# Will this change to a Trainium2 kernel pass its check?

The kernel runs 3 model parts in a row (beit, qwen317, starcoder3) on the 8 cores of one Trainium2 chip. It is written with Tile and Bass and kept as a source tree under src/, which a build step joins into one file. The check builds it, runs it in the instruction-level simulator with the race detector on, and compares the outputs with a reference. The source before the change passes.

## The change

~~~diff
--- a/src/beit/ln.py
+++ b/src/beit/ln.py
@@ -1,5 +1,5 @@
 from src.common.arena import narrow16
-from src.common.evac import by_act, by_dve
+from src.common.evac import by_act
 from src.common.stream import landed
 from src.common.types import AF, OP
 def stats(k, m):
@@ -10,7 +10,7 @@
     nc.vector.bn_stats(t.bst[:, m % 2, 1], t.bx[:, m, 512:]).then_inc(s.bs, 1)
     nc.vector.wait_ge(s.bs, m + 1)
     nc.vector.bn_aggr(t.bmv[:, m], t.bst[:, m % 2]).then_inc(s.bm, 1)
-    nc.scalar.wait_ge(s.cd, 5)
+    nc.scalar.wait_ge(s.cd, 6)
     nc.scalar.wait_ge(s.bm, m + 1)
     nc.scalar.activation(rs, t.bmv[:, m, 1:2], AF.Ln, bias=t.eps[:, 0:1], scale=1.0).then_inc(s.br, 1)
     nc.scalar.wait_ge(s.br, 2 * m + 1)
@@ -29,6 +29,5 @@
     for j in range(8):
         last = nc.tensor.transpose(bank[:, j * 128:j * 128 + 128], t.bxn[:, m % 2, j::8], t.ident[:])
     last.then_inc(s.pn, 1)
-    copy = by_act if m % 2 else by_dve
-    copy(k, t.bh0[:, :, m * 128:m * 128 + 128], bank.rearrange("p (j q) -> p j q", j=8), (s.pn, n + 1), s.fn[n % 4])
+    by_act(k, t.bh0[:, :, m * 128:m * 128 + 128], bank.rearrange("p (j q) -> p j q", j=8), (s.pn, n + 1), s.fn[n % 4])
 
--- a/src/beit/plan.py
+++ b/src/beit/plan.py
@@ -10,9 +10,11 @@
            ("bst", [128, 2, 2, 6], F32), ("bmv", [128, 5, 2], F32), ("brs", [128, 5], F32), ("brow", [1, 512], BF)),
     *stack(arena.BEIT_W, 0, 3, ("bqkv_w", [128, 3, 8, 128], BF), ("bo_w", [128, 1024], BF), ("bup_w", [128, 8, 512], BF), ("bdown_w", [128, 4, 1024], BF)),
     *stack(arena.ACTS, 0, 0, ("bx", [128, 5, 1024], BF), ("bh0", [128, 8, 640], BF), ("bxn", [128, 2, 1024], BF)),
-    *stack(arena.ACTS, 1, 3, ("bgot", [128, 5, 1024], BF), ("bhall", [128, 640, 8], BF)),
+    *stack(arena.ACTS, 1, 4, ("bgot", [128, 5, 1024], BF)),
+    *stack(arena.ACTS + 10_240, 1, 3, ("bhall", [128, 640, 8], BF)),
     *stack(arena.ACTS + 20_480, 1, 1, ("bpts", [128, 2, 640], BF), ("bmix", [128, 128], BF)),
-    *stack(arena.ACTS + 24_576, 0, 3, ("bpart", [128, 5, 1024], BF), ("bxt", [128, 80, 8], F32), ("bhs", [128, 80, 8], BF)),
+    *stack(arena.ACTS + 24_576, 0, 3, ("bpart", [128, 5, 1024], BF)),
+    *stack(arena.ACTS + 34_816, 0, 4, ("bxt", [128, 80, 8], F32), ("bhs", [128, 80, 8], BF)),
     *stack(arena.ACTS + 38_656, 0, 1, ("bqkv", [128, 5, 384], BF), ("bqkt", [128, 2, 640], BF), ("bpos", [128, 2, 1152], BF), ("bp", [128, 2, 2, 640], BF)),
     *stack(arena.ACTS + 38_656, 2, 3, ("bhr", [128, 2, 512], BF), ("bhidt", [128, 2, 512], BF)),
     *stack(arena.ACTS + 54_784, 0, 0, ("bxr", [80, 1024], BF), ("bbias", [1, 384], BF), ("bbiasf", [128, 384], F32)),
--- a/src/beit/qkv.py
+++ b/src/beit/qkv.py
@@ -4,36 +4,35 @@
 from src.common.evac import by_act
 from src.common.matmul import accumulate, flip
 from src.common.stream import landed
-from src.common.types import OP
+from src.common.types import AF, OP
 VEC, VEC2 = 16 * 5, 16 * 17
-ORDER = "T0 T1 B0 Q0 T2 Q1 F0 T3 Q2 F1 T4 Q3 F2 Q4 F3 F4".split()
+ORDER = "S0 S1 X0 B0 T0 S2 X1 T1 Q0 S3 X2 T2 Q1 F0 S4 X3 T3 Q2 F1 X4 T4 Q3 F2 Q4 F3 F4".split()
 def run(k, at):
-    nc, s = k.nc, k.s
-    slot = {(g[0], int(g[1])): at.n + i for i, g in enumerate(ORDER)}
+    nc, s, t = k.nc, k.s, k.t
+    groups = [g for g in ORDER if g[0] in "BTQF"]
+    slot = {(g[0], int(g[1])): at.n + i for i, g in enumerate(groups)}
     nc.vector.wait_ge(s.vec, VEC)
-    nc.vector.tensor_copy(k.t.bvecf[:, :16], k.t.bvec[:, :16]).then_inc(s.cd, 1)
-    ln.stats(k, 0)
-    ln.stats(k, 1)
+    nc.vector.tensor_copy(t.bvecf[:, :16], t.bvec[:, :16]).then_inc(s.cd, 1)
     for g in ORDER:
         kind, m = g[0], int(g[1])
-        n = slot[kind, m]
-        if kind == "T":
+        if kind == "S":
+            ln.stats(k, m)
+        elif kind == "X":
             ln.scale(k, m, slot)
-            ln.turn(k, m, n)
-            if m + 2 < 5:
-                ln.stats(k, m + 2)
+        elif kind == "T":
+            ln.turn(k, m, slot["T", m])
         elif kind == "B":
-            fold_norm(k, n)
+            fold_norm(k, slot["B", 0])
         elif kind == "Q":
-            product(k, m, n, slot["T", m], slot["B", 0])
+            product(k, m, slot["Q", m], slot["T", m], slot["B", 0])
         else:
-            turn_heads(k, m, n, slot["Q", m])
-    return at._replace(n=at.n + len(ORDER)), [slot["F", m] for m in range(5)]
+            turn_heads(k, m, slot["F", m], slot["Q", m])
+    return at._replace(n=at.n + len(groups)), [slot["F", m] for m in range(5)]
 def vectors(k):
     nc, s, t = k.nc, k.s, k.t
     nc.vector.wait_ge(s.vec2, VEC2)
     nc.vector.tensor_copy(t.bvecf[:, 16:], t.bvec[:, 16:]).then_inc(s.cd, 1)
-    nc.vector.wait_ge(s.cd, 8)
+    nc.vector.wait_ge(s.cd, 10)
     nc.vector.tensor_tensor(t.lsbo[:], vec(k, "ls_a"), vec(k, "b_o"), op=OP.mult).then_inc(s.cd, 1)
     nc.vector.tensor_tensor(t.lsbd[:], vec(k, "ls_m"), vec(k, "b_down"), op=OP.mult).then_inc(s.cd, 1)
 def fold_norm(k, n):
@@ -47,15 +46,18 @@
     accumulate(k, bank, lambda j: bias[:, j:j + 1].to_broadcast([128, 128]), lambda j: t.bqkv_w[:, :, j, :], 8, t.bbias[:]).then_inc(s.pn, 1)
     nc.vector.wait_ge(s.pn, n + 1)
     nc.vector.tensor_copy(t.bbiasf[:], bank).then_inc(s.fn[n % 4], 1)
-    nc.vector.wait_ge(s.cd, 6)
-    for j in range(8):
-        last = nc.vector.tensor_scalar(t.bqkv_w[:, :, j, :], t.bqkv_w[:, :, j, :], vec(k, "g_a")[:, j:j + 1], None, op0=OP.mult)
-    last.then_inc(s.cd, 1)
+    for eng, half in ((nc.vector, range(5)), (nc.scalar, range(5, 8))):
+        eng.wait_ge(s.pn, n + 1)
+        eng.wait_ge(s.cd, 7)
+        for j in half:
+            w, g = t.bqkv_w[:, :, j, :], vec(k, "g_a")[:, j:j + 1]
+            last = nc.vector.tensor_scalar(w, w, g, None, op0=OP.mult) if eng is nc.vector else nc.scalar.activation(w, w, AF.Copy, scale=g)
+        last.then_inc(s.cd, 1)
 def product(k, m, n, turned, bias):
     nc, s, t = k.nc, k.s, k.t
     nc.tensor.wait_ge(s.fn[n % 4], n // 4)
     nc.tensor.wait_ge(s.fn[turned % 4], turned // 4 + 1)
-    nc.tensor.wait_ge(s.cd, 7)
+    nc.tensor.wait_ge(s.cd, 9)
     bank = narrow(k, n)[:, :384]
     accumulate(k, bank, lambda j: t.bh0[:, j, m * 128:m * 128 + 128], lambda j: t.bqkv_w[:, :, j, :], 8).then_inc(s.pn, 1)
     nc.vector.wait_ge(s.pn, n + 1)
--- a/src/beit/residual.py
+++ b/src/beit/residual.py
@@ -15,7 +15,7 @@
             last = nc.tensor.matmul(bank[:, :, j], t.bxr[:, j::8], t.ident[:80, a:b], start=True, stop=True)
         last.then_inc(s.pn, 1)
         nc.vector.wait_ge(s.pn, n + 1)
-        nc.vector.wait_ge(s.cd, 9)
+        nc.vector.wait_ge(s.cd, 11)
         nc.vector.tensor_tensor(t.bxt[:, a:b, :], bank, long(t.lsbo[:], b - a), op=OP.add).then_inc(s.fn[n % 4], 1)
     for n in (at.n, at.n + 1):
         nc.vector.wait_ge(s.fn[n % 4], n // 4 + 1)
--- a/src/common/consts.py
+++ b/src/common/consts.py
@@ -3,8 +3,7 @@
 ROWS = stack(
     0, 0, 9, ("ident", [128, 128], BF), ("flip", [128, 128], BF), ("mask", [128, 128], BF), ("sel", [128, 16], BF),
     ("ones", [128, 128], F32), ("one", [1, 128], BF), ("eps", [128, 2], F32),
-)
-END = 1920
+) + stack(13_824, 0, 9, ("zeros", [128, 512], BF))
 def build(k):
     nc, s, t = k.nc, k.s, k.t
     for i, (m, value, pattern, base, op, fill) in enumerate((
@@ -17,6 +16,7 @@
         nc.gpsimd.affine_select(
             out=m[:], in_=m[:], pattern=pattern, base=base, channel_multiplier=1, compare_op=op, fill=fill,
         ).then_inc(s.cp, 1)
+    nc.vector.memset(t.zeros[:], 0.0).then_inc(s.cd, 1)
     nc.vector.memset(t.ones[:], 1.0).then_inc(s.cd, 1)
     nc.vector.memset(t.one[:], 1.0).then_inc(s.cd, 1)
     nc.vector.memset(t.eps[:, 0:1], 1e-6).then_inc(s.cd, 1)
--- /dev/null
+++ b/src/common/warm.py
@@ -0,0 +1,7 @@
+from src.common.arena import narrow
+def warm(k, n, count):
+    nc, s = k.nc, k.s
+    nc.tensor.wait_ge(s.fn[n % 4], n // 4)
+    for _ in range(count):
+        nc.tensor.matmul(narrow(k, n), k.t.ident[:], k.t.zeros[:], start=True, stop=True)
+
--- a/src/qwen317/plan.py
+++ b/src/qwen317/plan.py
@@ -11,23 +11,28 @@
     *stack(arena.QWEN_W + 24_576, 0, 5, ("qgu_w", [128, 2, 16, 768], BF), ("qdown_w", [128, 6, 2048], BF)),
     *stack(A + 62_720, 0, 4, ("qcg", [128, 2, 3, 128], F32), ("qsg", [128, 2, 3, 128], F32), ("qcs", [128, 2, 2, 64], BF), ("qg", [128, 2, 128], BF)),
     *stack(A + 42_752, 3, 5, ("qhall", [128, 256, 16], BF)),
-    *stack(A, 4, 5, ("qgot", [128, 2, 2048], BF), ("qpart", [128, 2, 2048], BF), ("qx", [128, 32, 16], F32)),
+    *stack(A + 10_240, 4, 5, ("qgot", [128, 2, 2048], BF), ("qx", [128, 32, 16], F32)),
+    *stack(A + 24_576, 4, 5, ("qpart", [128, 2, 2048], BF)),
     *stack(A + 50_944, 3, 5, ("qhs", [128, 32, 16], BF)),
-    *stack(A + 18_432, 4, 4, ("qn", [128, 2, 3, 128], F32), ("qsw", [128, 2, 3, 128], F32), ("qrot", [128, 2, 384], BF), ("qkt", [128, 3, 256], BF),
+    *stack(arena.BEIT_W, 4, 4, ("qn", [128, 2, 3, 128], F32), ("qsw", [128, 2, 3, 128], F32), ("qrot", [128, 2, 384], BF), ("qkt", [128, 3, 256], BF),
            ("qval", [128, 2, 128], BF), ("qp", [128, 4, 256], BF), ("qpts", [128, 512], BF), ("qmix", [128, 2, 256], BF)),
-    *stack(A + 18_432, 5, 5, ("qact", [128, 2, 768], F32), ("qhr", [128, 2, 768], BF), ("qhidt", [128, 2, 768], BF)),
+    *stack(A, 5, 5, ("qact", [128, 2, 768], F32), ("qhr", [128, 2, 768], BF)),
+    *stack(A + 20_480, 5, 5, ("qhidt", [128, 2, 768], BF)),
 ]
-def loads(k):
+def loads(k, part, gate=None):
     ins, t = k.ins, k.t
-    for n, a, b in (("q", 0, 256), ("k", 256, 384), ("v", 384, 512)):
+    if part == 0:
+        for n, a, b in (("q", 0, 256), ("k", 256, 384), ("v", 384, 512)):
+            for h in range(2):
+                yield f"qw{n}{h}", t.qqkv_w[:, 8 * h:8 * h + 8, a:b], by_features(ins[f"qwen317_w_{n}"])[:, h], gate
+        yield "qo_w", t.qo_w[:], by_rows(ins["qwen317_w_o"]), gate
+    if part < 2:
+        n = ("gate", "up")[part]
         for h in range(2):
-            yield f"qw{n}{h}", t.qqkv_w[:, 8 * h:8 * h + 8, a:b], by_features(ins[f"qwen317_w_{n}"])[:, h], None
-    yield "qo_w", t.qo_w[:], by_rows(ins["qwen317_w_o"]), None
-    for i, n in enumerate(("gate", "up")):
+            yield f"qw{n}{h}", t.qgu_w[:, part, 8 * h:8 * h + 8, :], by_features(ins[f"qwen317_w_{n}"])[:, h], gate
+    else:
         for h in range(2):
-            yield f"qw{n}{h}", t.qgu_w[:, i, 8 * h:8 * h + 8, :], by_features(ins[f"qwen317_w_{n}"])[:, h], None
-    for h in range(2):
-        yield f"qdown{h}", t.qdown_w[:, 3 * h:3 * h + 3, :], by_rows(ins["qwen317_w_down"])[:, 3 * h:3 * h + 3], None
+            yield f"qdown{h}", t.qdown_w[:, 3 * h:3 * h + 3, :], by_rows(ins["qwen317_w_down"])[:, 3 * h:3 * h + 3], gate
 def small(k, eng):
     ins, t, sem = k.ins, k.t, k.s.vec2
     for i, n in enumerate(("cos", "sin")):
--- a/src/qwen317/qkv.py
+++ b/src/qwen317/qkv.py
@@ -26,7 +26,7 @@
     nc.scalar.wait_ge(s.ra, ra + 2)
     nc.scalar.activation(ms, ms, AF.Exp, scale=-0.5).then_inc(s.ra, 1)
     nc.vector.wait_ge(s.ra, ra + 3)
-    nc.vector.wait_ge(s.cd, 11)
+    nc.vector.wait_ge(s.cd, 13)
     nc.vector.tensor_tensor(v, qk, ms.unsqueeze(2).to_broadcast([128, 3, 128]), op=OP.mult).then_inc(s.fw[w % 2], 1)
     nc.vector.wait_ge(s.fw[w % 2], 2 * (w // 2) + 2)
     nc.vector.tensor_tensor(sw[:, :, :64], v[:, :, 64:], t.qsg[:, m, :, :64], op=OP.mult)
--- a/src/schedule.py
+++ b/src/schedule.py
@@ -3,6 +3,7 @@
 from src.common import arena, consts, exchange, norm, sems, stream, vectors
 from src.common.rows import rows
 from src.common.types import At, BF, F32
+from src.common.warm import warm
 from src.qwen317 import attention as q_attn, mlp as q_mlp, plan as qwen, qkv as q_qkv, tables, tokens as q_tok
 from src.starcoder3 import mlp as s_mlp, plan as star, tokens as s_tok
 def run(tc, ins, outs):
@@ -12,7 +13,6 @@
         t = arena.place(nc, base, consts.ROWS + beit.ROWS + qwen.ROWS + star.ROWS)
         k = SimpleNamespace(tc=tc, nc=nc, ins=ins, outs=outs, s=sems.take(tc), t=t, psum=psum, load={})
         k.y = [nc.dram_tensor(f"y{i}", [n, d], BF) for i, (n, d) in enumerate(((640, 1024), (256, 2048), (128, 3072), (128, 3072)))]
-        k.pid = nc.sync.partition_id()
         tensors = lambda names: [getattr(t, n)[:] for n in names] + [psum[:, :]]
         with tc.tile_critical(name="first", done={(k.s.end[0], 4): tensors(n for n in vars(t) if n not in star.LATE), (k.s.got[8], 16): [k.y[0][:, :]], (k.s.got[17], 16): [k.y[1][:, :]]}):
             at = section(k)
@@ -35,14 +35,19 @@
         nc.scalar.dma_start(t.bbias[:, i * 128:i * 128 + 128], k.ins[f"beit_b_{n}"][:].unsqueeze(0)).then_inc(s.vec, 16)
     norm.table(k)
     consts.build(k)
+    nc.tensor.wait_ge(s.cp, 2)
+    nc.tensor.wait_ge(s.cd, 6)
+    warm(k, 0, 14)
     vectors.load(k, nc.gpsimd, s.vec2, t.bvec[:, 16:], [f"beit_{n}" for n in beit.VECTORS[2:]])
     nc.gpsimd.dma_start(t.brow[:], k.ins["beit_b_up"][:].unsqueeze(0)).then_inc(s.vec2, 16)
     vectors.load(k, nc.gpsimd, s.vec2, t.qvec, qwen.VECTORS)
     qwen.small(k, nc.gpsimd)
     nc.gpsimd.dma_start(t.srow[:], k.ins["starcoder3_b_up"][:].unsqueeze(0)).then_inc(s.vec2, 16)
+    k.pid = nc.sync.partition_id()
     stream.issue(k, beit.loads(k, 1))
-    stream.issue(k, qwen.loads(k))
-    nc.tensor.wait_ge(s.cp, 2)
+    stream.issue(k, qwen.loads(k, 0))
+    stream.issue(k, qwen.loads(k, 1, (s.got[3], 16)))
+    stream.issue(k, qwen.loads(k, 2, (s.got[7], 16)))
 def section(k):
     nc, s, t = k.nc, k.s, k.t
     begin(k)
@@ -54,14 +59,15 @@
     nc.gpsimd.wait_ge(s.credit[0], 16)
     b_attn.ready(k, turned)
     at = b_attn.run(k, at, (3, 4, 0, 1, 2), {3: (0, (3,)), 4: (1, (4,)), 2: (2, (0, 1, 2))})
+    at = b_mlp.enter(k, at, (0, 1), 3, (3, 4))
     tables.build(k)
-    at = b_mlp.enter(k, at, (0, 1), 3, (3, 4))
-    at = b_mlp.enter(k, at, (2,), 4, (0, 1, 2))
+    warm(k, at.n, 20)
     nc.tensor.wait_ge(s.vec2, b_qkv.VEC2)
     made = {}
-    for i, (m, x) in enumerate(((3, 3), (4, 3))):
+    for m in (3, 4):
         made[m] = at.n
-        at = b_mlp.up(k, at, m, x)
+        at = b_mlp.up(k, at, m, 3)
+    at = b_mlp.enter(k, at, (2,), 4, (0, 1, 2))
     at = b_mlp.down(k, at, 3, 0, made[3], [0])
     at = b_mlp.down(k, at, 4, 1, made[4], [1])
     b_mlp.send(k, 5, (3, 4), (at.w - 2, at.w - 1))
@@ -71,23 +77,26 @@
     at = b_mlp.down(k, at, 0, 2, made[0], [2])
     first = at.w - 1
     y_last = t.by[:, 48:, :]
+    norm.table(k)
     at = b_mlp.leave(k, at, 5, (3, 4))
-    norm.table(k)
     at = q_tok.arrive(k, at, 7, y_last)
     made[2] = at.n
     at = b_mlp.up(k, at, 2, 4)
     at = b_mlp.down(k, at, 1, 3, made[1], [2])
     at = b_mlp.down(k, at, 2, 4, made[2], [2])
     b_mlp.send(k, 6, (0, 1, 2), (first, at.w - 2, at.w - 1))
-    stream.issue(k, [g for g in star.loads(k, (s.pw, 2 * at.w), None, None) if g[0] in ("sup0", "sup1")])
+    exchange.grant(k, 1)
+    warm(k, at.n, 12)
+    return qwen_layer(k, at, y_last, (s.pw, 2 * at.w))
+def beit_rest(k, at):
+    nc, s, t = k.nc, k.s, k.t
     at = b_mlp.leave(k, at, 6, (0, 1, 2))
     at = rows(k, at, t.by[:], t.brows[:], (s.nd, at.dve))
     for n in (at.n - 2, at.n - 1):
         nc.gpsimd.wait_ge(s.fn[n % 4], n // 4 + 1)
     exchange.gather_rows(k, 8, k.y[0][:, :].rearrange("(m r p) f -> m r p f", m=5, r=8), t.brows[:])
-    exchange.grant(k, 1)
-    return qwen_layer(k, at, y_last)
-def qwen_layer(k, at, y):
+    return at
+def qwen_layer(k, at, y, beit_done):
     nc, s, t = k.nc, k.s, k.t
     w0 = at.w
     norm.table(k)
@@ -99,7 +108,6 @@
     for m in range(2):
         turned.append(at.n)
         at = q_qkv.rotate(k, at, m, w0 + m)
-    at = q_tok.keep(k, at, y)
     u = at.soft
     at = q_attn.score(k, at, 0, turned)
     at = q_attn.score(k, at, 1, turned)
@@ -107,19 +115,25 @@
     for m in range(2):
         at = q_attn.mix(k, at, m, u + 2 * m)
         q_attn.send(k, 9 + m, m, (at.w - 2, at.w - 1))
-    stream.issue(k, [g for g in star.loads(k, None, (s.pw, 2 * at.w), None) if g[0] in ("sup2", "sdown0")])
-    for m in range(2):
-        at = q_tok.enter(k, at, m, 9 + m, 11 + m, [7])
+    attention_done = (s.pw, 2 * at.w)
+    at = beit_rest(k, at)
+    at = q_tok.keep(k, at, y)
+    warm(k, at.n, 10)
+    at = q_tok.enter(k, at, 0, 9, 11, [7])
+    at = q_tok.enter(k, at, 1, 10, 12, [7])
+    warm(k, at.n, 10)
+    stream.issue(k, star.loads(k, 0, ((s.got[12], 16), beit_done, attention_done)))
     made = []
     for m in range(2):
         at = q_mlp.up(k, at, m, 11 + m)
         made.append(at.w - 1)
-    stream.issue(k, [g for g in star.loads(k, None, None, (s.pw, 2 * at.w)) if g[0] in ("sdown1", "sdown2")])
+    stream.issue(k, star.loads(k, 1, ((s.pw, 2 * at.w),)))
     for m in range(2):
         at = q_mlp.down(k, at, m, made[m], 9 + m)
         q_attn.send(k, 13 + m, m, (at.w - 2, at.w - 1))
     norm.table(k)
     for m in range(2):
+        warm(k, at.n, 6)
         n = at.n
         at = q_tok.leave(k, at, m, 13 + m)
         at = s_tok.arrive(k, at, m, 15 + m, n)
@@ -135,6 +149,7 @@
 def star_layer(k, at):
     nc, s, t = k.nc, k.s, k.t
     w0 = at.w
+    warm(k, at.n, 8)
     for m in range(2):
         at = s_mlp.up(k, at, m, 15 + m)
     for m in range(2):
@@ -142,6 +157,7 @@
         s_mlp.send(k, 18 + m, m, range(at.w - 3, at.w))
     for m in range(2):
         n = at.n
+        warm(k, at.n, 8)
         at = s_tok.leave(k, at, m, 18 + m)
         at = rows(k, at, t.sy[:, 16 * m:16 * m + 16, :], t.srows[:, m, :], (s.fn[n % 4], n // 4 + 1))
         for n in range(at.n - 6, at.n):
--- a/src/starcoder3/plan.py
+++ b/src/starcoder3/plan.py
@@ -5,24 +5,27 @@
 A, Q = arena.ACTS, arena.QWEN_W
 ROWS = [
     *stack(12_288, 0, 9, ("srow", [1, 768], BF)),
-    *stack(arena.BEIT_W, 4, 7, ("sup0_w", [128, 16, 768], BF)),
+    *stack(arena.BEIT_W, 5, 7, ("sup0_w", [128, 16, 768], BF)),
     *stack(Q, 5, 7, ("sup1_w", [128, 8, 768], BF), ("sdown0_w", [128, 2, 3072], BF)),
     *stack(Q + 24_576, 6, 7, ("shall", [128, 256, 24], BF), ("sdown1_w", [128, 4, 3072], BF), ("sgot", [128, 2, 3072], BF)),
-    *stack(A + 33_280, 4, 7, ("sx", [128, 32, 24], F32), ("shs", [128, 32, 24], BF), ("sy", [128, 32, 24], BF), ("shr", [128, 2, 768], BF)),
+    *stack(A + 33_280, 6, 7, ("sx", [128, 32, 24], F32), ("shs", [128, 32, 24], BF), ("sy", [128, 32, 24], BF), ("shr", [128, 2, 768], BF)),
     *stack(A, 7, 7, ("spart", [128, 2, 3072], BF), ("shidt", [128, 2, 768], BF)),
     *stack(A + 18_432, 7, 7, ("srows", [16, 2, 3072], BF)),
 ]
 LATE = ("sgot", "spart", "shidt", "srows", "sy", "shr")
-USED = (*LATE, "sx", "shall", "sup0_w", "sup1_w", "sdown0_w", "sdown1_w", "srow", "one", "ident", "sel")
-def loads(k, free_beit, free_attention, free_up):
-    up, down = by_features(k.ins["starcoder3_w_up"]), by_rows(k.ins["starcoder3_w_down"])
-    t = k.t
-    for h in range(2):
-        yield f"sup{h}", t.sup0_w[:, 8 * h:8 * h + 8, :], up[:, h], free_beit
-    yield "sup2", t.sup1_w[:], up[:, 2], free_attention
-    yield "sdown0", t.sdown0_w[:], down[:, 0:2], free_attention
-    for h in range(2):
-        yield f"sdown{h + 1}", t.sdown1_w[:, 2 * h:2 * h + 2, :], down[:, 2 * h + 2:2 * h + 4], free_up
+USED = (*LATE, "sx", "shall", "sup0_w", "sup1_w", "sdown0_w", "sdown1_w", "srow", "one", "ident", "sel", "zeros")
+def loads(k, part, gates):
+    up, down, t = by_features(k.ins["starcoder3_w_up"]), by_rows(k.ins["starcoder3_w_down"]), k.t
+    for gate in gates:
+        k.nc.sync.wait_ge(*gate)
+    if part == 0:
+        for h in range(2):
+            yield f"sup{h}", t.sup0_w[:, 8 * h:8 * h + 8, :], up[:, h], None
+        yield "sup2", t.sup1_w[:], up[:, 2], None
+        yield "sdown0", t.sdown0_w[:], down[:, 0:2], None
+    else:
+        for h in range(2):
+            yield f"sdown{h + 1}", t.sdown1_w[:, 2 * h:2 * h + 2, :], down[:, 2 * h + 2:2 * h + 4], None
 def up_weight(k, j, cols):
     return k.t.sup0_w[:, j, cols] if j < 16 else k.t.sup1_w[:, j - 16, cols]
 def down_weight(k, c, cols):
~~~

## Review

The change moves tiles in src/qwen317/plan.py, renumbers the counter cd and reorders work in src/schedule.py. In what order do lines 1 to 80 of src/schedule.py issue loads and hand-overs before the change?

~~~text
$ cat -n src/schedule.py | sed -n '1,80p'
1	from types import SimpleNamespace
2	from src.beit import attention as b_attn, mlp as b_mlp, plan as beit, qkv as b_qkv, residual as b_res
3	from src.common import arena, consts, exchange, norm, sems, stream, vectors
4	from src.common.rows import rows
5	from src.common.types import At, BF, F32
6	from src.qwen317 import attention as q_attn, mlp as q_mlp, plan as qwen, qkv as q_qkv, tables, tokens as q_tok
7	from src.starcoder3 import mlp as s_mlp, plan as star, tokens as s_tok
8	def run(tc, ins, outs):
9	    nc = tc.nc
10	    base = -(-nc.sbuf_base // 32) * 32
11	    with nc.sbuf_tensor("arena", [128, arena.SBUF // 2], BF), nc.psum_tensor("psum", [128, 4096], F32) as psum:
12	        t = arena.place(nc, base, consts.ROWS + beit.ROWS + qwen.ROWS + star.ROWS)
13	        k = SimpleNamespace(tc=tc, nc=nc, ins=ins, outs=outs, s=sems.take(tc), t=t, psum=psum, load={})
14	        k.y = [nc.dram_tensor(f"y{i}", [n, d], BF) for i, (n, d) in enumerate(((640, 1024), (256, 2048), (128, 3072), (128, 3072)))]
15	        k.pid = nc.sync.partition_id()
16	        tensors = lambda names: [getattr(t, n)[:] for n in names] + [psum[:, :]]
17	        with tc.tile_critical(name="first", done={(k.s.end[0], 4): tensors(n for n in vars(t) if n not in star.LATE), (k.s.got[8], 16): [k.y[0][:, :]], (k.s.got[17], 16): [k.y[1][:, :]]}):
18	            at = section(k)
19	            finish(k, 0)
20	        nc.sync.dma_start(outs[0][:, :], k.y[0][:, :])
21	        nc.sync.dma_start(outs[1][:, :], k.y[1][:, :])
22	        with tc.tile_critical(name="last", done={(k.s.end[1], 4): tensors(star.USED), (k.s.got[20], 16): [k.y[2][:, :]], (k.s.got[21], 16): [k.y[3][:, :]]}):
23	            star_layer(k, at)
24	            finish(k, 1)
25	        for m in range(2):
26	            nc.sync.dma_start(outs[2][128 * m:128 * m + 128, :], k.y[2 + m][:, :])
27	def finish(k, i):
28	    for eng in (k.nc.tensor, k.nc.scalar, k.nc.vector, k.nc.gpsimd):
29	        eng.drain().then_inc(k.s.end[i], 1)
30	def begin(k):
31	    nc, s, t = k.nc, k.s, k.t
32	    stream.issue(k, beit.loads(k, 0))
33	    vectors.load(k, nc.scalar, s.vec, t.bvec, [f"beit_{n}" for n in beit.VECTORS[:2]])
34	    for i, n in enumerate("qkv"):
35	        nc.scalar.dma_start(t.bbias[:, i * 128:i * 128 + 128], k.ins[f"beit_b_{n}"][:].unsqueeze(0)).then_inc(s.vec, 16)
36	    norm.table(k)
37	    consts.build(k)
38	    vectors.load(k, nc.gpsimd, s.vec2, t.bvec[:, 16:], [f"beit_{n}" for n in beit.VECTORS[2:]])
39	    nc.gpsimd.dma_start(t.brow[:], k.ins["beit_b_up"][:].unsqueeze(0)).then_inc(s.vec2, 16)
40	    vectors.load(k, nc.gpsimd, s.vec2, t.qvec, qwen.VECTORS)
41	    qwen.small(k, nc.gpsimd)
42	    nc.gpsimd.dma_start(t.srow[:], k.ins["starcoder3_b_up"][:].unsqueeze(0)).then_inc(s.vec2, 16)
43	    stream.issue(k, beit.loads(k, 1))
44	    stream.issue(k, qwen.loads(k))
45	    nc.tensor.wait_ge(s.cp, 2)
46	def section(k):
47	    nc, s, t = k.nc, k.s, k.t
48	    begin(k)
49	    at, turned = b_qkv.run(k, At())
50	    b_qkv.vectors(k)
51	    at = b_res.start(k, at)
52	    nc.gpsimd.wait_ge(s.pn, at.n)
53	    exchange.grant(k, 0)
54	    nc.gpsimd.wait_ge(s.credit[0], 16)
55	    b_attn.ready(k, turned)
56	    at = b_attn.run(k, at, (3, 4, 0, 1, 2), {3: (0, (3,)), 4: (1, (4,)), 2: (2, (0, 1, 2))})
57	    tables.build(k)
58	    at = b_mlp.enter(k, at, (0, 1), 3, (3, 4))
59	    at = b_mlp.enter(k, at, (2,), 4, (0, 1, 2))
60	    nc.tensor.wait_ge(s.vec2, b_qkv.VEC2)
61	    made = {}
62	    for i, (m, x) in enumerate(((3, 3), (4, 3))):
63	        made[m] = at.n
64	        at = b_mlp.up(k, at, m, x)
65	    at = b_mlp.down(k, at, 3, 0, made[3], [0])
66	    at = b_mlp.down(k, at, 4, 1, made[4], [1])
67	    b_mlp.send(k, 5, (3, 4), (at.w - 2, at.w - 1))
68	    for m in (0, 1):
69	        made[m] = at.n
70	        at = b_mlp.up(k, at, m, 4)
71	    at = b_mlp.down(k, at, 0, 2, made[0], [2])
72	    first = at.w - 1
73	    y_last = t.by[:, 48:, :]
74	    at = b_mlp.leave(k, at, 5, (3, 4))
75	    norm.table(k)
76	    at = q_tok.arrive(k, at, 7, y_last)
77	    made[2] = at.n
78	    at = b_mlp.up(k, at, 2, 4)
79	    at = b_mlp.down(k, at, 1, 3, made[1], [2])
80	    at = b_mlp.down(k, at, 2, 4, made[2], [2])
~~~

The lines up to 80 of src/schedule.py showed that line 15 takes pid before any load. In what order do the lines from 80 on run the second and third layers and close the kernel before the change?

~~~text
$ cat -n src/schedule.py | sed -n '81,151p'
81	    b_mlp.send(k, 6, (0, 1, 2), (first, at.w - 2, at.w - 1))
82	    stream.issue(k, [g for g in star.loads(k, (s.pw, 2 * at.w), None, None) if g[0] in ("sup0", "sup1")])
83	    at = b_mlp.leave(k, at, 6, (0, 1, 2))
84	    at = rows(k, at, t.by[:], t.brows[:], (s.nd, at.dve))
85	    for n in (at.n - 2, at.n - 1):
86	        nc.gpsimd.wait_ge(s.fn[n % 4], n // 4 + 1)
87	    exchange.gather_rows(k, 8, k.y[0][:, :].rearrange("(m r p) f -> m r p f", m=5, r=8), t.brows[:])
88	    exchange.grant(k, 1)
89	    return qwen_layer(k, at, y_last)
90	def qwen_layer(k, at, y):
91	    nc, s, t = k.nc, k.s, k.t
92	    w0 = at.w
93	    norm.table(k)
94	    for eng in (nc.scalar, nc.vector):
95	        eng.wait_ge(s.sent[6], 16)
96	    at = q_qkv.product(k, at, 0, 7)
97	    at = q_qkv.product(k, at, 1, 7)
98	    turned = []
99	    for m in range(2):
100	        turned.append(at.n)
101	        at = q_qkv.rotate(k, at, m, w0 + m)
102	    at = q_tok.keep(k, at, y)
103	    u = at.soft
104	    at = q_attn.score(k, at, 0, turned)
105	    at = q_attn.score(k, at, 1, turned)
106	    nc.gpsimd.wait_ge(s.credit[1], 16)
107	    for m in range(2):
108	        at = q_attn.mix(k, at, m, u + 2 * m)
109	        q_attn.send(k, 9 + m, m, (at.w - 2, at.w - 1))
110	    stream.issue(k, [g for g in star.loads(k, None, (s.pw, 2 * at.w), None) if g[0] in ("sup2", "sdown0")])
111	    for m in range(2):
112	        at = q_tok.enter(k, at, m, 9 + m, 11 + m, [7])
113	    made = []
114	    for m in range(2):
115	        at = q_mlp.up(k, at, m, 11 + m)
116	        made.append(at.w - 1)
117	    stream.issue(k, [g for g in star.loads(k, None, None, (s.pw, 2 * at.w)) if g[0] in ("sdown1", "sdown2")])
118	    for m in range(2):
119	        at = q_mlp.down(k, at, m, made[m], 9 + m)
120	        q_attn.send(k, 13 + m, m, (at.w - 2, at.w - 1))
121	    norm.table(k)
122	    for m in range(2):
123	        n = at.n
124	        at = q_tok.leave(k, at, m, 13 + m)
125	        at = s_tok.arrive(k, at, m, 15 + m, n)
126	    at = rows(k, at, t.qy[:], t.qrows[:], (s.nd, at.dve))
127	    for n in range(at.n - 4, at.n):
128	        nc.gpsimd.wait_ge(s.fn[n % 4], n // 4 + 1)
129	    exchange.gather_rows(k, 17, k.y[1][:, :].rearrange("(m r p) f -> m r p f", m=2, r=8), t.qrows[:])
130	    for x in range(17):
131	        nc.gpsimd.wait_ge(s.sent[x], 16)
132	    for c in range(2):
133	        nc.gpsimd.wait_ge(s.credit_sent[c], 16)
134	    return at
135	def star_layer(k, at):
136	    nc, s, t = k.nc, k.s, k.t
137	    w0 = at.w
138	    for m in range(2):
139	        at = s_mlp.up(k, at, m, 15 + m)
140	    for m in range(2):
141	        at = s_mlp.down(k, at, m, w0 + m)
142	        s_mlp.send(k, 18 + m, m, range(at.w - 3, at.w))
143	    for m in range(2):
144	        n = at.n
145	        at = s_tok.leave(k, at, m, 18 + m)
146	        at = rows(k, at, t.sy[:, 16 * m:16 * m + 16, :], t.srows[:, m, :], (s.fn[n % 4], n // 4 + 1))
147	        for n in range(at.n - 6, at.n):
148	            nc.gpsimd.wait_ge(s.fn[n % 4], n // 4 + 1)
149	        exchange.gather_rows(k, 20 + m, k.y[2 + m][:, :].rearrange("(m r p) f -> m r p f", m=1, r=8), t.srows[:, m, :])
150	    for x in range(17, 22):
151	        nc.gpsimd.wait_ge(s.sent[x], 16)
~~~

The two reads of src/schedule.py showed the old order: line 83 runs leave before grant 1 on line 88, and line 102 runs keep before attention. Hazards named: shared arena bytes, counts on cd, the sync queue behind gates, and psum banks used by warm. In src/beit/ln.py, which waits guard bst, bxn and bmv when stats and scale run in the new ORDER?

~~~text
$ cat -n src/beit/ln.py | sed -n '1,33p'
1	from src.common.arena import narrow16
2	from src.common.evac import by_act, by_dve
3	from src.common.stream import landed
4	from src.common.types import AF, OP
5	def stats(k, m):
6	    nc, s, t = k.nc, k.s, k.t
7	    rs = t.brs[:, m:m + 1]
8	    nc.vector.wait_ge(*landed(k, f"bx{m}"))
9	    nc.vector.bn_stats(t.bst[:, m % 2, 0], t.bx[:, m, :512])
10	    nc.vector.bn_stats(t.bst[:, m % 2, 1], t.bx[:, m, 512:]).then_inc(s.bs, 1)
11	    nc.vector.wait_ge(s.bs, m + 1)
12	    nc.vector.bn_aggr(t.bmv[:, m], t.bst[:, m % 2]).then_inc(s.bm, 1)
13	    nc.scalar.wait_ge(s.cd, 5)
14	    nc.scalar.wait_ge(s.bm, m + 1)
15	    nc.scalar.activation(rs, t.bmv[:, m, 1:2], AF.Ln, bias=t.eps[:, 0:1], scale=1.0).then_inc(s.br, 1)
16	    nc.scalar.wait_ge(s.br, 2 * m + 1)
17	    nc.scalar.activation(rs, rs, AF.Exp, scale=-0.5).then_inc(s.br, 1)
18	def scale(k, m, slot):
19	    nc, s, t = k.nc, k.s, k.t
20	    if m >= 2:
21	        nc.vector.wait_ge(s.pn, slot["T", m - 2] + 1)
22	    nc.vector.wait_ge(s.br, 2 * m + 2)
23	    nc.vector.tensor_scalar(t.bxn[:, m % 2], t.bx[:, m], t.bmv[:, m, 0:1], t.brs[:, m:m + 1], op0=OP.subtract, op1=OP.mult).then_inc(s.bx, 1)
24	def turn(k, m, n):
25	    nc, s, t = k.nc, k.s, k.t
26	    nc.tensor.wait_ge(s.fn[n % 4], n // 4)
27	    nc.tensor.wait_ge(s.bx, m + 1)
28	    bank = narrow16(k, n)
29	    for j in range(8):
30	        last = nc.tensor.transpose(bank[:, j * 128:j * 128 + 128], t.bxn[:, m % 2, j::8], t.ident[:])
31	    last.then_inc(s.pn, 1)
32	    copy = by_act if m % 2 else by_dve
33	    copy(k, t.bh0[:, :, m * 128:m * 128 + 128], bank.rearrange("p (j q) -> p j q", j=8), (s.pn, n + 1), s.fn[n % 4])
~~~

Lines 10 to 23 showed bxn reuse held by the pn wait on T of m - 2; in the new ORDER T0 stands before X2, so it holds. In src/beit/qkv.py, which engines evacuate Q, B and F, and who raises cd?

~~~text
$ cat -n src/beit/qkv.py | sed -n '32,70p'
32	def vectors(k):
33	    nc, s, t = k.nc, k.s, k.t
34	    nc.vector.wait_ge(s.vec2, VEC2)
35	    nc.vector.tensor_copy(t.bvecf[:, 16:], t.bvec[:, 16:]).then_inc(s.cd, 1)
36	    nc.vector.wait_ge(s.cd, 8)
37	    nc.vector.tensor_tensor(t.lsbo[:], vec(k, "ls_a"), vec(k, "b_o"), op=OP.mult).then_inc(s.cd, 1)
38	    nc.vector.tensor_tensor(t.lsbd[:], vec(k, "ls_m"), vec(k, "b_down"), op=OP.mult).then_inc(s.cd, 1)
39	def fold_norm(k, n):
40	    nc, s, t = k.nc, k.s, k.t
41	    nc.tensor.wait_ge(s.vec, VEC)
42	    for c in "qkv":
43	        nc.tensor.wait_ge(*landed(k, f"bw{c}"))
44	    nc.tensor.wait_ge(s.fn[n % 4], n // 4)
45	    bias = vec(k, "b_a", f32=False)
46	    bank = narrow(k, n)[:, :384]
47	    accumulate(k, bank, lambda j: bias[:, j:j + 1].to_broadcast([128, 128]), lambda j: t.bqkv_w[:, :, j, :], 8, t.bbias[:]).then_inc(s.pn, 1)
48	    nc.vector.wait_ge(s.pn, n + 1)
49	    nc.vector.tensor_copy(t.bbiasf[:], bank).then_inc(s.fn[n % 4], 1)
50	    nc.vector.wait_ge(s.cd, 6)
51	    for j in range(8):
52	        last = nc.vector.tensor_scalar(t.bqkv_w[:, :, j, :], t.bqkv_w[:, :, j, :], vec(k, "g_a")[:, j:j + 1], None, op0=OP.mult)
53	    last.then_inc(s.cd, 1)
54	def product(k, m, n, turned, bias):
55	    nc, s, t = k.nc, k.s, k.t
56	    nc.tensor.wait_ge(s.fn[n % 4], n // 4)
57	    nc.tensor.wait_ge(s.fn[turned % 4], turned // 4 + 1)
58	    nc.tensor.wait_ge(s.cd, 7)
59	    bank = narrow(k, n)[:, :384]
60	    accumulate(k, bank, lambda j: t.bh0[:, j, m * 128:m * 128 + 128], lambda j: t.bqkv_w[:, :, j, :], 8).then_inc(s.pn, 1)
61	    nc.vector.wait_ge(s.pn, n + 1)
62	    nc.vector.wait_ge(s.fn[bias % 4], bias // 4 + 1)
63	    nc.vector.tensor_tensor(t.bqkv[:, m, :], bank, t.bbiasf[:], op=OP.add).then_inc(s.fn[n % 4], 1)
64	def turn_heads(k, m, n, made):
65	    nc, s, t = k.nc, k.s, k.t
66	    nc.tensor.wait_ge(s.fn[made % 4], made // 4 + 1)
67	    flip(k, n, t.bqkv[:, m, :256], 2)
68	    by_act(k, t.bqkt[:, :, m * 128:m * 128 + 128], k_bank(k, n), (s.pn, n + 1), s.fn[n % 4])
69	def k_bank(k, n):
70	    return narrow(k, n)[:, :128].bitcast(k.t.ident.dtype).rearrange("p (i q) -> p i q", i=2)
~~~

Lines 48 to 68 showed DVE evacuates B and Q and ACT evacuates F; the new ACT half must finish before cd reaches 9, since the DVE copy of line 35 follows all Q evacuations, which wait on it. Which other lines of src/ use cd, cp, END or pid, so that any unshifted threshold or earlier use of pid is seen?

~~~text
$ grep -rnE 's\.cd|s\.cp\b|END|pid|zeros|LATE|consts\.' src
src/starcoder3/plan.py:15:LATE = ("sgot", "spart", "shidt", "srows", "sy", "shr")
src/starcoder3/plan.py:16:USED = (*LATE, "sx", "shall", "sup0_w", "sup1_w", "sdown0_w", "sdown1_w", "srow", "one", "ident", "sel")
src/qwen317/tables.py:12:    last.then_inc(s.cd, 1)
src/qwen317/attention.py:12:    nc.tensor.wait_ge(s.cp, 6)
src/qwen317/qkv.py:29:    nc.vector.wait_ge(s.cd, 11)
src/schedule.py:12:        t = arena.place(nc, base, consts.ROWS + beit.ROWS + qwen.ROWS + star.ROWS)
src/schedule.py:15:        k.pid = nc.sync.partition_id()
src/schedule.py:17:        with tc.tile_critical(name="first", done={(k.s.end[0], 4): tensors(n for n in vars(t) if n not in star.LATE), (k.s.got[8], 16): [k.y[0][:, :]], (k.s.got[17], 16): [k.y[1][:, :]]}):
src/schedule.py:37:    consts.build(k)
src/schedule.py:45:    nc.tensor.wait_ge(s.cp, 2)
src/common/consts.py:7:END = 1920
src/common/consts.py:15:        nc.gpsimd.memset(m[:], value).then_inc(s.cp, 1)
src/common/consts.py:16:        nc.gpsimd.wait_ge(s.cp, 2 * i + 1)
src/common/consts.py:19:        ).then_inc(s.cp, 1)
src/common/consts.py:20:    nc.vector.memset(t.ones[:], 1.0).then_inc(s.cd, 1)
src/common/consts.py:21:    nc.vector.memset(t.one[:], 1.0).then_inc(s.cd, 1)
src/common/consts.py:22:    nc.vector.memset(t.eps[:, 0:1], 1e-6).then_inc(s.cd, 1)
src/common/consts.py:23:    nc.vector.memset(t.eps[:, 1:2], 1e-5).then_inc(s.cd, 1)
src/common/consts.py:24:    nc.vector.wait_ge(s.cp, 2)
src/common/consts.py:26:        nc.vector.tensor_reduce(t.sel[:], t.ident[:].rearrange("k (r p) -> k p r", p=16), axis=AX.X, op=OP.add).then_inc(s.cd, 1)
src/beit/plan.py:31:        yield f"bxr{m}", t.bxr[16 * m:16 * m + 16, :], ins["beit_x"][bass.ds(k.pid * 16 + m * 128, 16), :], None
src/beit/ln.py:13:    nc.scalar.wait_ge(s.cd, 5)
src/beit/attention.py:12:    nc.tensor.wait_ge(s.cp, 4)
src/beit/qkv.py:14:    nc.vector.tensor_copy(k.t.bvecf[:, :16], k.t.bvec[:, :16]).then_inc(s.cd, 1)
src/beit/qkv.py:35:    nc.vector.tensor_copy(t.bvecf[:, 16:], t.bvec[:, 16:]).then_inc(s.cd, 1)
src/beit/qkv.py:36:    nc.vector.wait_ge(s.cd, 8)
src/beit/qkv.py:37:    nc.vector.tensor_tensor(t.lsbo[:], vec(k, "ls_a"), vec(k, "b_o"), op=OP.mult).then_inc(s.cd, 1)
src/beit/qkv.py:38:    nc.vector.tensor_tensor(t.lsbd[:], vec(k, "ls_m"), vec(k, "b_down"), op=OP.mult).then_inc(s.cd, 1)
src/beit/qkv.py:50:    nc.vector.wait_ge(s.cd, 6)
src/beit/qkv.py:53:    last.then_inc(s.cd, 1)
src/beit/qkv.py:58:    nc.tensor.wait_ge(s.cd, 7)
src/beit/residual.py:18:        nc.vector.wait_ge(s.cd, 9)
~~~

In the list, lines 20 to 26 of src/common/consts.py raise cd five times, six with zeros, and bvecf makes seven, so the new waits 6 and 7 fit. The list showed every cd wait of the old code: 5 on ACT, 7 on the tensor queue, and 6, 8, 9 and 11 on DVE, each shifted in the change; tables raises cd once more. In src/common/stream.py, which semaphore and queue does a load take, and is a gate waited on each group?

~~~text
$ cat -n src/common/stream.py | sed -n '1,18p'
1	from src.common.sems import LOADS
2	def issue(k, loads):
3	    nc, ring = k.nc, k.s.ld
4	    for name, dst, src, gate in loads:
5	        i = len(k.load)
6	        k.load[name] = i
7	        if gate is not None:
8	            nc.sync.wait_ge(*gate)
9	        if i >= LOADS:
10	            nc.sync.wait_ge(ring[i % LOADS], 16 * (i // LOADS))
11	        nc.sync.dma_start(dst, src).then_inc(ring[i % LOADS], 16)
12	def landed(k, name):
13	    i = k.load[name]
14	    return k.s.ld[i % LOADS], 16 * (i // LOADS + 1)
15	def by_features(w):
16	    return w.rearrange("(h p j) n -> p h j n", p=128, j=8)
17	def by_rows(w):
18	    return w.rearrange("(c p) n -> p c n", p=128)
~~~

In src/common/exchange.py, on which engine do the exchanges and grants run, and what increments got, sent, credit and credit_sent, so that grant 1 before the BEiT rest can be judged?

~~~text
$ cat -n src/common/exchange.py | sed -n '1,11p'
1	def scatter(k, x, out, in_):
2	    return k.nc.gpsimd.remote_dma_broadcast_einops(
3	        out, in_, remote_sem=k.s.got[x], local_sem=k.s.sent[x], rearrange="R (S p) m f -> S (R p) m f", sizes={"p": 16})
4	def gather(k, x, out, in_):
5	    return k.nc.gpsimd.remote_dma_broadcast_einops(
6	        out, in_, remote_sem=k.s.got[x], local_sem=k.s.sent[x], repeat="R p m f -> S p m R f")
7	def gather_rows(k, x, out, in_):
8	    return k.nc.gpsimd.remote_dma_broadcast_einops(
9	        out, in_, remote_sem=k.s.got[x], local_sem=k.s.sent[x], repeat="R (m p) f -> S m R p f", sizes={"p": 16})
10	def grant(k, c):
11	    return k.nc.gpsimd.remote_sem_update_broadcast(remote_sem=k.s.credit[c], local_sem=k.s.credit_sent[c])
~~~

Loads keep the same ring order, waiting ring turns on the sync queue, and exchanges run on the gpsimd queue with got and sent per index. One hazard is named: qpart at ACTS + 24,576 takes the bytes of bpart, whose sends 5 and 6 must have left. In src/beit/mlp.py, which bpart rows do sends 5 and 6 read, and where is sent waited?

~~~text
$ cat -n src/beit/mlp.py | sed -n '1,58p'
1	from src.beit import residual
2	from src.beit.plan import vec
3	from src.common import exchange
4	from src.common.arena import narrow, narrow16, wide
5	from src.common.evac import by_act, by_dve
6	from src.common.matmul import accumulate, flip, fold
7	from src.common.norm import layer_norm
8	from src.common.stream import landed
9	from src.common.types import AF
10	def enter(k, at, x_in, x_out, tiles):
11	    nc, s, t, n = k.nc, k.s, k.t, at.n
12	    a, b = 16 * tiles[0], 16 * tiles[-1] + 16
13	    for x in x_in:
14	        nc.tensor.wait_ge(s.got[x], 16)
15	    sums = fold(k, n, [t.bgot[:, m, :] for m in tiles], 8)
16	    at = residual.add(k, at._replace(n=n + 1), n, sums, "ls_a", a, b, t.bxt[:, a:b, :])
17	    at = layer_norm(k, at, t.bxt[:, a:b, :], vec(k, "g_m"), vec(k, "b_m"), 1024, 0, t.bhs[:, a:b, :])
18	    nc.gpsimd.wait_ge(s.nd, at.dve)
19	    exchange.gather(k, x_out, t.bhall[:, 8 * a:8 * b, :].rearrange("p (m r t) c -> p m r (t c)", r=8, t=16),
20	                    t.bhs[:, a:b, :].rearrange("p (m t) c -> p m (t c)", t=16))
21	    return residual.add_bias(k, at, a, b)
22	def up(k, at, m, x):
23	    nc, s, t, n = k.nc, k.s, k.t, at.n
24	    nc.tensor.wait_ge(s.got[x], 16)
25	    nc.tensor.wait_ge(*landed(k, "bup_w"))
26	    nc.tensor.wait_ge(s.fn[n % 4], n // 4)
27	    accumulate(k, narrow(k, n), lambda j: t.bhall[:, m * 128:m * 128 + 128, j], lambda j: t.bup_w[:, j, :], 8, t.brow[:]).then_inc(s.pn, 1)
28	    nc.scalar.wait_ge(s.pn, n + 1)
29	    nc.scalar.activation(t.bhr[:, at.hid % 2, :], narrow(k, n), AF.Gelu_apprx_tanh).then_inc(s.fn[n % 4], 1)
30	    return at._replace(n=n + 1, hid=at.hid + 1)
31	def down(k, at, m, i, made, sent):
32	    nc, s, t, n = k.nc, k.s, k.t, at.n
33	    nc.tensor.wait_ge(s.fn[made % 4], made // 4 + 1)
34	    flip(k, n, t.bhr[:, i % 2, :], 4)
35	    by_dve(k, t.bhidt[:, i % 2, :], narrow16(k, n)[:, :512], (s.pn, n + 1), s.fn[n % 4])
36	    nc.tensor.wait_ge(*landed(k, "bdown_w"))
37	    nc.tensor.wait_ge(s.fn[n % 4], n // 4 + 1)
38	    w = at.w
39	    nc.tensor.wait_ge(s.fw[w % 2], 2 * (w // 2))
40	    for h in range(2):
41	        cols = slice(h * 512, h * 512 + 512)
42	        accumulate(k, wide(k, w)[:, cols], lambda c: t.bhidt[:, i % 2, c * 128:c * 128 + 128], lambda c: t.bdown_w[:, c, cols], 4).then_inc(s.pw, 1)
43	        for x in sent:
44	            (nc.scalar if h else nc.vector).wait_ge(s.sent[x], 16)
45	        (by_act if h else by_dve)(k, t.bpart[:, m, cols], wide(k, w)[:, cols], (s.pw, 2 * w + 1 + h), s.fw[w % 2])
46	    return at._replace(n=n + 1, w=w + 1)
47	def send(k, x, tiles, ends):
48	    nc, s, t = k.nc, k.s, k.t
49	    for w in ends:
50	        nc.gpsimd.wait_ge(s.fw[w % 2], 2 * (w // 2) + 2)
51	    a, b = tiles[0], tiles[-1] + 1
52	    exchange.scatter(k, x, t.bgot[:, a:b, :], t.bpart[:, a:b, :])
53	def leave(k, at, x_in, tiles):
54	    nc, s, t, n = k.nc, k.s, k.t, at.n
55	    a, b = 16 * tiles[0], 16 * tiles[-1] + 16
56	    nc.tensor.wait_ge(s.got[x_in], 16)
57	    sums = fold(k, n, [t.bgot[:, m, :] for m in tiles], 8)
58	    return residual.add(k, at._replace(n=n + 1), n, sums, "ls_m", a, b, t.by[:, a:b, :])
~~~

Lines 22 to 52, with src/schedule.py lines 67 and 81, showed send 5 reads bpart rows 3 and 4, send 6 rows 0 to 2, and that grant 1, behind send 6 waiting on fw of the last down, follows each read of bhall by up. New qgot lies on bhall, not bgot. In src/qwen317/tokens.py, what do keep, arrive, enter and leave read, write and wait for?

~~~text
$ cat -n src/qwen317/tokens.py | sed -n '1,41p'
1	from src.common import exchange
2	from src.common.matmul import fold
3	from src.common.norm import rms_norm
4	from src.common.types import OP
5	from src.qwen317.plan import vec
6	def arrive(k, at, x, y):
7	    nc, s, t = k.nc, k.s, k.t
8	    at = rms_norm(k, at, y, vec(k, "qwen317_g_a"), 1024, 0, t.qhs[:])
9	    nc.gpsimd.wait_ge(s.nd, at.dve)
10	    exchange.gather(k, x, spread(t.qhall[:]), t.qhs[:].rearrange("p (m t) c -> p m (t c)", t=16))
11	    return at
12	def keep(k, at, y):
13	    nc, s, t = k.nc, k.s, k.t
14	    nc.vector.tensor_copy(t.qx[:].rearrange("p t (h j) -> p t h j", h=2), y.unsqueeze(2).to_broadcast([128, 32, 2, 8])).then_inc(s.nd, 1)
15	    return at._replace(dve=at.dve + 1)
16	def enter(k, at, m, x_in, x_out, sent):
17	    nc, s, t, n = k.nc, k.s, k.t, at.n
18	    own = slice(16 * m, 16 * m + 16)
19	    nc.tensor.wait_ge(s.got[x_in], 16)
20	    sums = fold(k, n, [t.qgot[:, m, :]], 16)
21	    nc.vector.wait_ge(s.nd, at.dve)
22	    nc.vector.wait_ge(s.pn, n + 1)
23	    nc.vector.tensor_tensor(t.qx[:, own, :], t.qx[:, own, :], sums, op=OP.add).then_inc(s.fn[n % 4], 1)
24	    nc.vector.wait_ge(s.fn[n % 4], n // 4 + 1)
25	    for x in sent:
26	        nc.vector.wait_ge(s.sent[x], 16)
27	    at = rms_norm(k, at._replace(n=n + 1), t.qx[:, own, :], vec(k, "qwen317_g_m"), 2048, 0, t.qhs[:, own, :])
28	    nc.gpsimd.wait_ge(s.nd, at.dve)
29	    exchange.gather(k, x_out, spread(t.qhall[:])[:, m:m + 1], t.qhs[:, own, :].rearrange("p (m t) c -> p m (t c)", t=16))
30	    return at
31	def leave(k, at, m, x_in):
32	    nc, s, t, n = k.nc, k.s, k.t, at.n
33	    own = slice(16 * m, 16 * m + 16)
34	    nc.tensor.wait_ge(s.got[x_in], 16)
35	    sums = fold(k, n, [t.qgot[:, m, :]], 16)
36	    nc.vector.wait_ge(s.pn, n + 1)
37	    nc.vector.tensor_tensor(t.qy[:, own, :], t.qx[:, own, :], sums, op=OP.add).then_inc(s.fn[n % 4], 1)
38	    nc.vector.wait_ge(s.fn[n % 4], n // 4 + 1)
39	    return at._replace(n=n + 1)
40	def spread(hall):
41	    return hall.rearrange("p (m r t) c -> p m r (t c)", r=8, t=16)
~~~

Lines 6 to 29 showed keep is one DVE copy into qx, now before enter, which waits on nd and adds the fold of qgot; arrive writes qhall on the peers. In src/qwen317/attention.py, which engines touch qp, qpts, qmix and qpart, and what do score, mix and send wait for?

~~~text
$ cat -n src/qwen317/attention.py | sed -n '1,56p'
1	from src.common import exchange
2	from src.common.arena import narrow, narrow16, wide
3	from src.common.evac import by_act, by_dve
4	from src.common.matmul import accumulate, flip
5	from src.common.softmax import peak, weigh
6	from src.common.stream import landed
7	from src.qwen317.config import SCALE
8	def score(k, at, m, turned):
9	    nc, s, t = k.nc, k.s, k.t
10	    n, wd = turned[m], (m + 1) * 128
11	    nc.tensor.wait_ge(s.fn[n % 4], n // 4 + 1)
12	    nc.tensor.wait_ge(s.cp, 6)
13	    for e in range(2):
14	        w = at.w + e
15	        nc.tensor.wait_ge(s.fw[w % 2], 2 * (w // 2))
16	        nc.tensor.matmul(wide(k, w)[:, :wd], t.qkt[:, e, m * 128:wd], t.qkt[:, 2, :wd], start=True, stop=False)
17	        nc.tensor.matmul(wide(k, w)[:, m * 128:wd], t.ident[:], t.mask[:], start=False, stop=True).then_inc(s.pw, 2)
18	    for e in range(2):
19	        peak(k, at.soft + e, at.w + e, wd, SCALE, t.qp[:, 2 * m + e, :wd])
20	    for e in range(2):
21	        weigh(k, at.soft + e, at.w + e, t.qp[:, 2 * m + e, :wd])
22	    return at._replace(w=at.w + 2, soft=at.soft + 2)
23	def mix(k, at, m, u):
24	    nc, s, t, n, b = k.nc, k.s, k.t, at.n, m + 1
25	    bank = narrow16(k, n)
26	    nc.tensor.wait_ge(s.fn[n % 4], n // 4)
27	    nc.tensor.wait_ge(s.sp, u + 2)
28	    for e in range(2):
29	        for r in range(b):
30	            i = (e * b + r) * 128
31	            last = nc.tensor.transpose(bank[:, i:i + 128], t.qp[:, 2 * m + e, r * 128:r * 128 + 128], t.ident[:])
32	    last.then_inc(s.pn, 1)
33	    by_dve(k, t.qpts[:, :256 * b], bank[:, :256 * b], (s.pn, n + 1), s.fn[n % 4])
34	    nc.tensor.wait_ge(s.fn[(n + 1) % 4], (n + 1) // 4)
35	    nc.tensor.wait_ge(s.fn[n % 4], n // 4 + 1)
36	    for e in range(2):
37	        for r in range(b):
38	            i = (e * b + r) * 128
39	            last = nc.tensor.matmul(narrow(k, n + 1)[:, e * 128:e * 128 + 128], t.qval[:, r, :], t.qpts[:, i:i + 128], start=r == 0, stop=r == m)
40	    last.then_inc(s.pn, 1)
41	    by_act(k, t.qmix[:, m, :], narrow(k, n + 1)[:, :256], (s.pn, n + 2), s.fn[(n + 1) % 4])
42	    nc.tensor.wait_ge(*landed(k, "qo_w"))
43	    nc.tensor.wait_ge(s.fn[(n + 1) % 4], (n + 1) // 4 + 1)
44	    for i in range(2):
45	        w = at.w + i
46	        nc.tensor.wait_ge(s.fw[w % 2], 2 * (w // 2))
47	        for h in range(2):
48	            cols, half = slice(1024 * i + 512 * h, 1024 * i + 512 * h + 512), slice(512 * h, 512 * h + 512)
49	            accumulate(k, wide(k, w)[:, half], lambda e: t.qmix[:, m, e * 128:e * 128 + 128], lambda e: t.qo_w[:, e, cols], 2).then_inc(s.pw, 1)
50	            (by_act if h else by_dve)(k, t.qpart[:, m, cols], wide(k, w)[:, half], (s.pw, 2 * w + 1 + h), s.fw[w % 2])
51	    return at._replace(n=n + 2, w=at.w + 2)
52	def send(k, x, m, ends):
53	    nc, s, t = k.nc, k.s, k.t
54	    for w in ends:
55	        nc.gpsimd.wait_ge(s.fw[w % 2], 2 * (w // 2) + 2)
56	    exchange.scatter(k, x, t.qgot[:, m:m + 1, :], t.qpart[:, m:m + 1, :])
~~~

Lines 13 to 50 showed DVE and ACT writing qpart after pw of products that stand behind got of 7 on the tensor queue, if product waits so, and qp, qpts, qmix read by the tensor queue before pw of 2 * w. In src/qwen317/qkv.py, does product wait got, and which engines write qn, qrot, qkt and qval in BEIT_W?

~~~text
$ cat -n src/qwen317/qkv.py | sed -n '1,41p'
1	from src.common.arena import narrow16, wide
2	from src.common.evac import by_act
3	from src.common.matmul import accumulate, flip
4	from src.common.stream import landed
5	from src.common.types import AF, AX, OP
6	def product(k, at, m, x):
7	    nc, s, t, w = k.nc, k.s, k.t, at.w
8	    nc.tensor.wait_ge(s.got[x], 16)
9	    for n in "qkv":
10	        for h in range(2):
11	            nc.tensor.wait_ge(*landed(k, f"qw{n}{h}"))
12	    nc.tensor.wait_ge(s.fw[w % 2], 2 * (w // 2))
13	    accumulate(k, wide(k, w)[:, :512], lambda j: t.qhall[:, m * 128:m * 128 + 128, j], lambda j: t.qqkv_w[:, j, :], 16).then_inc(s.pw, 2)
14	    by_act(k, t.qval[:, m, :], wide(k, w)[:, 384:512], (s.pw, 2 * w + 2), s.fw[w % 2])
15	    return at._replace(w=w + 1)
16	def rotate(k, at, m, w):
17	    nc, s, t, n = k.nc, k.s, k.t, at.n
18	    qk = wide(k, w)[:, :384].rearrange("t (h d) -> t h d", h=3)
19	    v, sw, ms, rd, ra = t.qn[:, m], t.qsw[:, m], t.qms[:, m], 4 * m, 3 * m
20	    nc.scalar.wait_ge(s.pw, 2 * w + 2)
21	    nc.scalar.activation(sw, qk, AF.Square).then_inc(s.ra, 1)
22	    nc.vector.wait_ge(s.ra, ra + 1)
23	    nc.vector.tensor_reduce(ms, sw, axis=AX.X, op=OP.add).then_inc(s.rd, 1)
24	    nc.scalar.wait_ge(s.rd, rd + 1)
25	    nc.scalar.activation(ms, ms, AF.Ln, bias=t.eps[:, 0:1], scale=1.0 / 128).then_inc(s.ra, 1)
26	    nc.scalar.wait_ge(s.ra, ra + 2)
27	    nc.scalar.activation(ms, ms, AF.Exp, scale=-0.5).then_inc(s.ra, 1)
28	    nc.vector.wait_ge(s.ra, ra + 3)
29	    nc.vector.wait_ge(s.cd, 11)
30	    nc.vector.tensor_tensor(v, qk, ms.unsqueeze(2).to_broadcast([128, 3, 128]), op=OP.mult).then_inc(s.fw[w % 2], 1)
31	    nc.vector.wait_ge(s.fw[w % 2], 2 * (w // 2) + 2)
32	    nc.vector.tensor_tensor(sw[:, :, :64], v[:, :, 64:], t.qsg[:, m, :, :64], op=OP.mult)
33	    nc.vector.tensor_tensor(sw[:, :, 64:], v[:, :, :64], t.qsg[:, m, :, 64:], op=OP.mult).then_inc(s.rd, 1)
34	    nc.vector.wait_ge(s.rd, rd + 2)
35	    nc.vector.tensor_tensor(v, v, t.qcg[:, m], op=OP.mult).then_inc(s.rd, 1)
36	    nc.vector.wait_ge(s.rd, rd + 3)
37	    nc.vector.tensor_tensor(t.qrot[:, m, :].rearrange("t (h d) -> t h d", h=3), v, sw, op=OP.add).then_inc(s.rd, 1)
38	    nc.tensor.wait_ge(s.rd, rd + 4)
39	    flip(k, n, t.qrot[:, m, :], 3)
40	    by_act(k, t.qkt[:, :, m * 128:m * 128 + 128], narrow16(k, n)[:, :384].rearrange("p (h q) -> p h q", h=3), (s.pn, n + 1), s.fn[n % 4])
41	    return at._replace(n=n + 1)
~~~

src/qwen317/qkv.py line 8 showed product waits got of 7 on the tensor queue, lines 14 to 40 that ACT and DVE write qval, qsw, qn and qkt after pw. The new fold_norm chooses by eng is nc.vector, so object identity decides which engine runs each half. One hazard is open: pid is now taken inside a critical region. In src/common/matmul.py, do fold and flip wait for fn of their own bank before writing it, so that a warm product ahead on the tensor queue meets the same count as the next user of that bank?

~~~text
$ cat -n src/common/matmul.py | sed -n '1,25p'
1	from src.common.arena import narrow, narrow16
2	def accumulate(k, out, left, right, n, row=None):
3	    nc = k.nc
4	    for j in range(n):
5	        last = nc.tensor.matmul(out, left(j), right(j), start=j == 0, stop=j == n - 1 and row is None)
6	    if row is not None:
7	        last = nc.tensor.matmul(out, k.t.one[:], row, start=False, stop=True)
8	    return last
9	def flip(k, n, rows, count):
10	    nc, s = k.nc, k.s
11	    bank = narrow16(k, n)
12	    nc.tensor.wait_ge(s.fn[n % 4], n // 4)
13	    for i in range(count):
14	        last = nc.tensor.transpose(bank[:, i * 128:i * 128 + 128], rows[:, i * 128:i * 128 + 128], k.t.ident[:])
15	    last.then_inc(s.pn, 1)
16	def fold(k, n, parts, chunks):
17	    nc, s = k.nc, k.s
18	    sums = narrow(k, n)[:, :16 * len(parts) * chunks].rearrange("p (t c) -> p t c", c=chunks)
19	    nc.tensor.wait_ge(s.fn[n % 4], n // 4)
20	    for i, part in enumerate(parts):
21	        for c in range(chunks):
22	            h, j = divmod(c, 8)
23	            last = nc.tensor.matmul(sums[:, 16 * i:16 * i + 16, c], part[:, h * 1024 + j:h * 1024 + 1024:8], k.t.sel[:], start=True, stop=True)
24	    last.then_inc(s.pn, 1)
25	    return sums
~~~

fold and flip take each narrow bank behind fn n // 4, as warm does. pid inside the critical region stays open, as does engine identity in fold_norm. Which result does the check give for the changed kernel?

## Verdict

1. Changed: LayerNorm order, split weight scaling, cd counts, tile addresses, load gates, warm products, and leave 6 after attention.
2. cd: six in consts, bvecf 7, halves 8 and 9, vectors 10 to 12, tables 13; the new waits match. DVE reaches vectors only after Q evacuations, which need 9.
3. bst and bxn: X(m) precedes S(m+2), T(m) precedes X(m+2); ln.py line 21 still guards bxn. No engine cycle appears.
4. qgot over bhall: up reads bhall ahead of the last down; send 6 waits on its fw before grant 1. bgot no longer shares bytes with qgot.
5. qpart over bpart: ACT and DVE wait sent[6]. Row 3 of send 5 is covered by got[7], since peers pass leave 5 before exchange 7.
6. qn to qmix over BEiT weights: written after pw of product, behind up 2 on the tensor queue; bdown_w starts higher. sup0 waits got[12] and both pw gates.
7. warm waits fn n // 4, as the next user does, on the same queue; zeros starts where srow ends.
8. Sync gates got[3], got[7] and got[12] need only loads issued earlier.
9. Open: partition_id inside the critical region, and eng is nc.vector. The heaviest risk, step 5, comes out ordered.

Forecast: passes.

## The check

~~~text
tile_stack_beit_qwen317_starcoder3.py: 32 modules, 1141 lines
Relative error of output 0 in the simulator: 3.371e-03
Relative error of output 1 in the simulator: 4.711e-03
Relative error of output 2 in the simulator: 5.296e-03
1 passed
~~~

## What the pass rests on

The check passed, with relative errors of 3.371e-03, 4.711e-03 and 5.296e-03. The change puts qpart onto bpart rows 0 to 3 and lets attention run before leave 6, so the sent[6] wait in qwen_layer is tested. Does the race detector report qpart against the read of send 6 without it?

The wait of ACT and DVE on sent[6] in qwen_layer holds the writes of qpart (ACTS + 24,576) until send 6 has read bpart rows 0 to 2, which lie on the same bytes. The product waits got[7], which through the peers' leave 5 shows that send 5 arrived, but does not show that send 6 did; leave 6, with got[6], now follows attention. Without the wait nothing read orders the evacuations in mix against the remote DMA's read of bpart, so the kernel should fail with a data race.

~~~diff
--- a/src/schedule.py
+++ b/src/schedule.py
@@ -100,8 +100,6 @@
     nc, s, t = k.nc, k.s, k.t
     w0 = at.w
     norm.table(k)
-    for eng in (nc.scalar, nc.vector):
-        eng.wait_ge(s.sent[6], 16)
     at = q_qkv.product(k, at, 0, 7)
     at = q_qkv.product(k, at, 1, 7)
     turned = []
~~~

The race detector should stop the run with a RaceCondition: likely an ACT or DVE write of qpart in mix against the read of bpart by the remote DMA of exchange 6.

~~~text
tile_stack_beit_qwen317_starcoder3.py: 32 modules, 1139 lines
E   concourse.bass_interp.WorkerRaceCondition: Worker process crashed during simulation: 1 (exit code 1), 2 (exit code 1), 3 (exit code 1), 4 (exit code 1), 5 (exit code 1), 6 (exit code 1), 7 (exit code 1), 8 (exit code 1)
E   Worker 1 raised bass_rust.RaceCondition: Single-core race (core 0)
E   WRITE(timed_kernel/qpart_157) without proper synchronization with prior op READ(timed_kernel/bpart_125) that updates sent6 to 16, but this WRITE only waited on sent6 >= 0. The prior op reads the source of core 0's remote-DMA group 8: 1 of 8 directions arrived; core 0 semaphore 147: arrival value 2, this WRITE is ordered after 0 (semaphore values counted in increments since the start of the program).
E   Prior Instruction I-1381 :  PL RemoteDMABroadcastHostgenTriggerAnt wait:S[fw0]>=16 out=[dt.bfloat16@timed_kernel/bgot_121_set:[[5120, 128], [1, 3072]]] in=[dt.bfloat16@timed_kernel/bpart_125_set:[[5120, 128], [1, 3072]]] contiguous_bytes=6144 remote_sem=147 remote_sem_name=got6 local_sem_update=SyncUpdate(sync_type='semaphore', id=191, ant_name='sent6', update_mode='sem-add-imm', update_value=16, update_reg=None) src_stride_d=4194304 src_stride_i=262144 src_stride_j=0 dst_stride_s=4194304 dst_stride_i=262144 dst_stride_j=0 dim_i=16 dim_j=1 dst_shared=False cce=0 cce_dtype=0 replica_group_size=8 port_peer_only=False  layer=timed_kernel
E   Current Instruction I-1574 : DVE TensorCopy wait:S[pw]>=43 out=[dt.bfloat16@timed_kernel/qpart_157_set:[[4096, 128], [1, 512]]] in=[dt.float32@psum_set+1024:[[4096, 128], [1, 512]]]  update:S[fw1]++1 layer=timed_kernel
E   Prior READ AP: PhysicalAccessPattern(ap=[[5120, 16], [1, 3072]], offset=0, dtype=dt.bfloat16, dynamic_ap_info=None, memref='timed_kernel/bpart_125', memsetref='timed_kernel/bpart_125_set', shape_register=None, bass_ap=None)
E   Current WRITE AP: PhysicalAccessPattern(ap=[[4096, 128], [1, 512]], offset=0, dtype=dt.bfloat16, dynamic_ap_info=None, memref='timed_kernel/qpart_157', memsetref='timed_kernel/qpart_157_set', shape_register=None, bass_ap=None)
E   Shadow view of prior READ:445
E   Shadow view of current WRITE:415
E   Prior Instruction Traceback:
E     File "test_sim_stack_beit_qwen317_starcoder3.py", line 1161, in test_tile_stack_beit_qwen317_starcoder3
E       _rtest()
E     File "test_sim_stack_beit_qwen317_starcoder3.py", line 867, in test_tile_stack_beit_qwen317_starcoder3
E       _ret = tile_stack_beit_qwen317_starcoder3_kernel(tc, ins, outs)
E     File "src/main.py:14, in tile_stack_beit_qwen317_starcoder3_kernel
E       schedule__run(tc, ins, outs)
E     File "src/schedule.py:18, in schedule__run
E       at = schedule__section(k)
E     File "src/schedule.py:87, in schedule__section
E       beit_mlp__send(k, 6, (0, 1, 2), (first, at.w - 2, at.w - 1))
E     File "src/beit/mlp.py:52, in beit_mlp__send
E       common_exchange__scatter(k, x, t.bgot[:, a:b, :], t.bpart[:, a:b, :])
E     File "src/common/exchange.py:2, in common_exchange__scatter
E       return k.nc.gpsimd.remote_dma_broadcast_einops(
E     File "concourse/bass.py", line 830, in remote_dma_broadcast_einops
E   Current Instruction Traceback:
E     File "test_sim_stack_beit_qwen317_starcoder3.py", line 1161, in test_tile_stack_beit_qwen317_starcoder3
E       _rtest()
E     File "test_sim_stack_beit_qwen317_starcoder3.py", line 867, in test_tile_stack_beit_qwen317_starcoder3
E       _ret = tile_stack_beit_qwen317_starcoder3_kernel(tc, ins, outs)
E     File "src/main.py:14, in tile_stack_beit_qwen317_starcoder3_kernel
E       schedule__run(tc, ins, outs)
E     File "src/schedule.py:18, in schedule__run
E       at = schedule__section(k)
E     File "src/schedule.py:90, in schedule__section
E       return schedule__qwen_layer(k, at, y_last, (s.pw, 2 * at.w))
E     File "src/schedule.py:114, in schedule__qwen_layer
E       at = qwen317_attention__mix(k, at, m, u + 2 * m)
E     File "src/qwen317/attention.py:50, in qwen317_attention__mix
...
E     File "src/common/evac.py:6, in common_evac__by_dve
E       k.nc.vector.tensor_copy(out, bank).then_inc(free, 1)
E   caused by RuntimeError: in instruction I-1574: OpDebugInfo(OpDebugInfoData { op_name: None, tensorizer_id: None, filename: Some("tile_stack_beit_qwen317_starcoder3.py"), lineno: Some(51), bass_funcname: Some("common_evac__by_dve"), kernel_name: Some("test_tile_stack_beit_qwen317_starcoder3:timed_kernel"), 
E   (The other workers' errors are in this exception's `raised`, and on stderr.)
1 failed
~~~

## Why

In src/qwen317/plan.py the change puts qpart at ACTS + 24,576, where bpart begins in src/beit/plan.py. Send 6 reads bpart rows 0 to 2. In qwen_layer of src/schedule.py, ACT and DVE wait for sent[6] before mix writes qpart. With both waits the kernel passed; with both removed, worker 1 raised RaceCondition: a DVE copy into qpart, which had waited only on sent6 >= 0, against the bpart read of send 6. The runs do not isolate the ACT wait, row 3 of send 5, the renumbered cd waits, the earlier grant 1 or the load gates.

In the source before the change and in the version that passed, writes of attention tiles that reuse bytes of bpart stood behind the sent[6] waits; removing both from the latter brought a data race.

Read before the verdict: src/schedule.py:1-80, src/schedule.py:81-151, src/beit/ln.py:1-33, src/beit/qkv.py:32-70, src/common/stream.py:1-18, src/common/exchange.py:1-11, src/beit/mlp.py:1-58, src/qwen317/tokens.py:1-41, src/qwen317/attention.py:1-56, src/qwen317/qkv.py:1-41, src/common/matmul.py:1-25.
